# Will this change to a Trainium2 kernel pass its check?

The kernel runs 3 model parts in a row (vith, minicpm2, bitnet) on the 8 cores of one Trainium2 chip. It is written with Tile and Bass and kept as a source tree under src/, which a build step joins into one file. The check builds it, runs it in the instruction-level simulator with the race detector on, and compares the outputs with a reference. The source before the change passes.

## The change

~~~diff
--- a/src/bitnet/config.py
+++ b/src/bitnet/config.py
@@ -4,14 +4,14 @@
 HEADS = KV * GROUP
 QC, KC = D // 8, KV * E // 8
 QKV = QC + 2 * KC
+HALF, COLS = 64, (128, 128, 64)
 HIDDEN, HC, TILES = 3456, 432, 4
 PAIRS = MINE * KV
 SCALE = 0.088388348
-X1 = 1536
+X1, AGAIN = 1536, 1024
 SHARDS = {
     **{f"bitnet_w_{n}": (None, EIGHT) for n in ("q", "k", "v", "o", "gate", "up", "down")},
     "bitnet_k_past": (EIGHT, None, None, None), "bitnet_v_past": (EIGHT, None, None, None),
 }
-PACKED = [("bitnet_g_a", D), ("bitnet_g_m", D)]
-COLUMNS = [("bitnet_cos", 64, 64), ("bitnet_sin", 64, 64)]
+COLUMNS = [("bitnet_cos", 64, 64), ("bitnet_sin", 64, 64), ("bitnet_g_a", D, 128)]
 
--- a/src/bitnet/mlp.py
+++ b/src/bitnet/mlp.py
@@ -5,26 +5,31 @@
 from src.common.weave_cost import SOON, pe
 def up(k):
     k.stream.need("b.wg", "b.wu")
-    nc, hT = k.nc, k.kept["b.h2T"]
+    nc, (main, halves) = k.nc, k.kept["b.h2g"]
+    tiles = [main[:, r, BATCH * m : BATCH * m + BATCH] for r in range(8) for m in range(2)] + [halves[:, BATCH * (2 * i + 1) : BATCH * (2 * i + 2)] for i in range(4)]
     gate, upper = k.bank(FAST, [128, TILES, BATCH]), k.bank(FAST, [128, TILES, BATCH])
+    t, hidT = k.sbuf("b.gated", [128, TILES, BATCH], F32), k.sbuf("b.hidT", [128, TILES, BATCH])
+    parts = ((slice(0, 128), slice(0, TILES - 1)), (slice(0, HC % 128), slice(TILES - 1, TILES)))
     for ps, w in ((gate, k.kept["b.wg"]), (upper, k.kept["b.wu"])):
         for m in range(TILES):
             lo, hi = 128 * m, min(HC, 128 * m + 128)
             for f in range(KT):
-                nc.tensor.matmul(ps[: hi - lo, m, :], w[:, f, lo:hi], hT[:, f, :], start=f == 0, stop=f == KT - 1)
+                nc.tensor.matmul(ps[: hi - lo, m, :], w[:, f, lo:hi], tiles[f], start=f == 0, stop=f == KT - 1)
+        if ps is gate:
+            for part in parts:
+                r = k.kept["b.r2"][part[0], :].unsqueeze(1).to_broadcast([part[0].stop, part[1].stop - part[1].start, BATCH])
+                nc.vector.scalar_tensor_tensor(out=t[part], in0=gate[part], scalar=0.0, in1=r, op0=ALU.max, op1=ALU.mult)
+                nc.scalar.activation(out=t[part], in_=t[part], func=ACT.Square)
+                nc.vector.tensor_tensor(out=t[part], in0=t[part], in1=r, op=ALU.mult)
         yield pe(TILES * KT, BATCH)
-    r, t, hidT = k.sbuf("b.relu", [128, TILES, BATCH], F32), k.sbuf("b.gated", [128, TILES, BATCH], F32), k.sbuf("b.hidT", [128, TILES, BATCH])
-    for rows, tiles in ((slice(0, 128), slice(0, TILES - 1)), (slice(0, HC % 128), slice(TILES - 1, TILES))):
-        part = rows, tiles
-        nc.scalar.activation(out=r[part], in_=gate[part], func=ACT.Relu)
-        nc.vector.tensor_tensor(out=t[part], in0=r[part], in1=upper[part], op=ALU.mult)
-        nc.vector.tensor_tensor(out=hidT[part], in0=t[part], in1=r[part], op=ALU.mult)
+    for part in parts:
+        nc.vector.tensor_tensor(out=hidT[part], in0=t[part], in1=upper[part], op=ALU.mult)
     [hidg] = k.traffic.receive("f", [[128, 8, TILES * BATCH]])
     k.kept["b.hidg"] = hidg
     x, full = k.traffic.piece([hidg[:, :, : (TILES - 1) * BATCH], hidg[: HC % 128, :, (TILES - 1) * BATCH :]]), (TILES - 1) * BATCH
     x.gather(hidg[:, :, :full], hidT[:, : TILES - 1, :].rearrange("p m t -> p (m t)"), "R p c -> S p R c")
     x.gather(hidg[: HC % 128, :, full:], hidT[: HC % 128, TILES - 1, :], "R p c -> S p R c")
-    x.arrive(first=True)
+    x.arrive()
 def down(k):
     k.stream.need("b.wd")
     nc, hidg, w = k.nc, k.kept["b.hidg"], k.kept["b.wd"]
--- a/src/bitnet/norm.py
+++ b/src/bitnet/norm.py
@@ -1,26 +1,63 @@
 import concourse.bass as bass
 from src.bitnet import rows
-from src.bitnet.config import BATCH, D, KT, QC, X1
-from src.common import down, owner
-from src.common.group import FAST
+from src.bitnet.config import AGAIN, BATCH, COLS, D, HALF, KT, QC, X1
+from src.common import down, owner, transpose
+from src.common.group import FAST, place
+from src.common.kit import ALU, F32
 from src.common.weave import Wait
-from src.common.weave_cost import LANDED
+from src.common.weave_cost import LANDED, pe
 from src.minicpm2.config import CFG as MINICPM
+OWN = X1 // 128
+def _tile(x, f):
+    e, c = divmod(128 * f, X1 // 8)
+    n = min(128, X1 // 8 - c)
+    at = [X1 // 8 * place(e) + c] + [X1 // 8 * place(e + 1)] * (n < 128)
+    return [x[:, a : a + n] for a in at]
 def run(k):
-    nc, got, x = k.nc, k.traffic.slots["x"], k.sbuf("b.x", [128, D])
+    got = k.traffic.slots["x"]
     yield from down.sum_shares(k, MINICPM, FAST, k.kept["m.x1f"])
     k.traffic.receive("f", [])
     e = k.traffic.piece([got[:, :X1]])
     owner.gather_rows(e, got[:, :X1], k.kept["m.yf"][:, 0, :])
     e.arrive()
     yield Wait(LANDED)
+    x, gain = got[:BATCH, :X1], k.cols["bitnet_g_a"]
+    hT = k.kept["b.h1T"] = k.sbuf("b.h1T", [128, KT, BATCH])
+    rows.turn(k, [_tile(x, f) for f in range(8)], gain, hT, [(0, "dve"), (OWN, "dve")])
+    yield pe(8, BATCH)
+    rows.turn(k, [_tile(x, f) for f in range(8, OWN)], gain, hT, [(8, "act")])
+    yield pe(4, BATCH)
+def root(k):
+    x = k.traffic.slots["x"][:BATCH, :X1]
+    by, e = x.rearrange("t (j l c) -> t j l c", j=4, l=2), X1 // 8
+    rest = AGAIN - 5 * e
+    twice = [(by[:, :, 0, :], 2.0), (x[:, e : 2 * e], 2.0), (x[:, 3 * e : 3 * e + rest], 1.0)]
+    k.kept["b.r1"] = rows.root(k, ("b.ss", "b.j"), [by[:, 1:, 1, :]], twice)
+    yield 0.0
+def residual(k):
+    nc, x, got = k.nc, k.sbuf("b.x", [128, D]), k.traffic.slots["x"]
     to, from_ = owner.eighths(x[:BATCH, :X1], False), owner.eighths(got[:BATCH, :X1], True)
     nc.vector.tensor_copy(out=to[:, :, 0, :], in_=from_[:, :, 0, :])
     nc.scalar.copy(out=to[:, :, 1, :], in_=from_[:, :, 1, :])
-    nc.vector.tensor_copy(out=x[:BATCH, X1:], in_=x[:BATCH, : D - X1])
-    hT = k.kept["b.h1T"] = k.sbuf("b.h1T", [128, KT, BATCH])
-    yield from rows.turned_norm(k, ("b.ss", "b.hn"), x[:BATCH, :], k.packed["bitnet_g_a"], hT)
-    xres = k.kept["b.xres"] = k.sbuf("b.xres", [128, QC])
+    nc.vector.tensor_copy(out=x[:BATCH, X1:], in_=x[:BATCH, :AGAIN])
+    xres = k.sbuf("b.xres", [128, QC])
     pid = nc.scalar.partition_id()
     nc.scalar.dma_start(out=xres[:BATCH, :], in_=x[:BATCH, bass.ds(pid * QC, QC)])
+    yield 0.0
+    xT, xg, gain = k.sbuf("b.xT", [128, len(COLS), BATCH]), k.sbuf("b.xg", [128, len(COLS), BATCH]), k.kept["b.gain"]
+    ps = transpose.blocks(k, FAST, [xres[:BATCH, 128 * c : 128 * c + n] for c, n in enumerate(COLS)], rows=BATCH)
+    for c, n in enumerate(COLS):
+        nc.vector.tensor_copy(out=xT[:n, c, :], in_=ps[:n, c, :])
+        nc.vector.tensor_scalar(out=xg[:n, c, :], in0=ps[:n, c, :], scalar1=gain[:n, c : c + 1], scalar2=None, op0=ALU.mult)
+    k.kept.update({"b.xT": xT, "b.xg": xg})
+    yield 0.0
+def load_gain(k):
+    nc = k.nc
+    raw, out = k.sbuf("c.gain16", [128, len(COLS)]), k.sbuf("c.gain", [128, len(COLS)], F32)
+    mine = k.ins["bitnet_g_m"][:].rearrange("(r f) -> r f", r=8)[bass.ds(nc.gpsimd.partition_id(), 1), :].squeeze(0)
+    nc.gpsimd.memset(raw[:], 0.0)
+    nc.gpsimd.dma_start(out=raw[:, 0:2], in_=mine[: 2 * 128].rearrange("(m p) -> p m", p=128))
+    nc.gpsimd.dma_start(out=raw[:HALF, 2:3], in_=mine[2 * 128 :].rearrange("(m p) -> p m", p=HALF))
+    nc.gpsimd.tensor_copy(out=out[:], in_=raw[:])
+    k.kept["b.gain"] = out
 
--- a/src/bitnet/oproj.py
+++ b/src/bitnet/oproj.py
@@ -1,31 +1,51 @@
-from src.bitnet import rows
-from src.bitnet.config import BATCH, HEADS, KT, QC
+from src.bitnet.config import BATCH, COLS, D, HALF, HEADS, KT, QC
+from src.common import norms
 from src.common.group import FAST
-from src.common.kit import ALU, F32
+from src.common.kit import ACT, ALU, F32
 from src.common.weave import Wait
 from src.common.weave_cost import SOON, pe
 def run(k):
     k.stream.need("b.wo")
-    nc, w = k.nc, k.kept["b.wo"]
+    nc, w, gain = k.nc, k.kept["b.wo"], k.kept["b.gain"]
+    xT, xg = k.kept["b.xT"], k.kept["b.xg"]
     yield Wait(SOON)
-    mixo, half = k.sbuf("b.mixo", [128, HEADS, BATCH]), HEADS // 2
-    src = k.kept["b.mixg"][:].rearrange("p r (h j) -> p r h j", h=HEADS)
-    dst = mixo[:].rearrange("p h (r j) -> p r h j", r=8)
-    nc.vector.tensor_copy(out=dst[:, :, :half, :], in_=src[:, :, :half, :])
-    nc.scalar.copy(out=dst[:, :, half:, :], in_=src[:, :, half:, :])
-    ps = k.bank(FAST, [128, QC])
-    for f in range(KT):
-        nc.tensor.matmul(ps[:BATCH, :], mixo[:, f, :], w[:, f, :], start=f == 0, stop=f == KT - 1)
-    yield pe(KT, QC)
-    x1 = k.kept["b.x1"] = k.sbuf("b.x1", [128, QC], F32)
-    nc.vector.tensor_tensor(out=x1[:BATCH, :], in0=ps[:BATCH, :], in1=k.kept["b.xres"][:BATCH, :], op=ALU.add)
-    x1h = k.sbuf("b.x1h", [128, QC])
-    nc.scalar.copy(out=x1h[:BATCH, :], in_=x1[:BATCH, :])
-    [xg] = k.traffic.receive("f", [[128, 8, QC]])
-    e = k.traffic.piece([xg])
-    e.gather(xg[:BATCH, :, :], x1h[:BATCH, :], "R t c -> S t R c")
+    mix = k.kept["b.mixg"][:].rearrange("p r (h j) -> p r h j", h=HEADS)
+    ps, h = k.bank(FAST, [128, len(COLS), BATCH]), k.sbuf("b.h2", [128, len(COLS), BATCH])
+    main, halves = k.traffic.receive("f", [[128, 8, 2 * BATCH], [128, 9 * BATCH]])
+    k.kept["b.h2g"] = main, halves
+    e = k.traffic.piece([main, halves])
+    for c, n in enumerate(COLS):
+        for f in range(KT):
+            nc.tensor.matmul(ps[:n, c, :], w[:, f, 128 * c : 128 * c + n], mix[:, :, f, :], start=f == 0, stop=f == KT - 1)
+        nc.vector.scalar_tensor_tensor(out=h[:n, c, :], in0=ps[:n, c, :], scalar=gain[:n, c : c + 1], in1=xg[:n, c, :], op0=ALU.mult, op1=ALU.add)
+        if c == 1:
+            e.gather(main[:], h[:, :2, :].rearrange("p m t -> p (m t)"), "R p c -> S p R c")
+    by = lambda half: halves[HALF * half : HALF * half + HALF, BATCH * (1 - half) : BATCH * (9 - half)].rearrange("p (r t) -> p r t", r=8)
+    for half in range(2):
+        e.gather(by(half), h[:HALF, 2, :], "R p c -> S p R c")
     e.arrive()
-    yield Wait(SOON)
-    hT = k.kept["b.h2T"] = k.sbuf("b.h2T", [128, KT, BATCH])
-    yield from rows.turned_norm(k, ("b.ss2", "b.hm"), xg[:BATCH, :, :].rearrange("t r c -> t (r c)"), k.packed["bitnet_g_m"], hT)
+    yield pe(3 * KT, BATCH)
+    x1T, sq = k.sbuf("b.x1T", [128, len(COLS), BATCH], F32), k.sbuf("b.sq", [128, len(COLS), BATCH], F32)
+    for part in ((slice(0, 128), slice(0, 2)), (slice(0, HALF), slice(2, 3))):
+        nc.vector.tensor_tensor(out=x1T[part], in0=ps[part], in1=xT[part], op=ALU.add)
+        nc.scalar.activation(out=sq[part], in_=x1T[part], func=ACT.Square)
+    total, mine = k.bank(FAST, [1, BATCH]), k.sbuf("b.ss2", [1, BATCH], F32)
+    for c, n in enumerate(COLS):
+        nc.tensor.matmul(total[:], k.ones32[:n, 0:1], sq[:n, c, :], start=c == 0, stop=c == len(COLS) - 1)
+    nc.scalar.copy(out=mine[:1, :], in_=total[:])
+    got = k.traffic.sums
+    e = k.traffic.piece([got[:8, :BATCH]])
+    e.gather(got[:8, :BATCH], mine[:1, :], "R p c -> S (R p) c")
+    e.arrive()
+    ps, x1 = k.bank(FAST, [128, QC]), k.sbuf("b.x1", [128, QC], F32)
+    for c, n in enumerate(COLS):
+        nc.tensor.transpose(ps[:BATCH, 128 * c : 128 * c + n], x1T[:n, c, :], k.ident32[:n, :n])
+    nc.scalar.copy(out=x1[:BATCH, :], in_=ps[:BATCH, :])
+    k.kept["b.x1"] = x1
+def root(k):
+    ps, r = k.bank(FAST, [128, BATCH]), k.sbuf("b.r2", [128, BATCH], F32)
+    k.nc.tensor.matmul(ps[:], k.ones32[:8, :], k.traffic.sums[:8, :BATCH], start=True, stop=True)
+    norms.rstd(k, r[:], ps[:], scale=1.0 / D)
+    k.kept["b.r2"] = r
+    yield 0.0
 
--- a/src/bitnet/plan.py
+++ b/src/bitnet/plan.py
@@ -4,15 +4,14 @@
 REGIONS = [
     ("b.kn", PAIRS * 256, ("b.keys",)), ("b.kT", PAIRS * 256, attn), ("b.v", PAIRS * 256, attn), ("b.turn", 256, attn),
     *[(f"b.w{n}", KT * c * 2, qkv) for n, c in (("q", QC), ("kv", 2 * KC))], ("b.wo", KT * QC * 2, oproj), ("b.wg", KT * HC * 2, up), ("b.wu", KT * HC * 2, up), ("b.wd", 32 * QC * 2, down),
-    ("b.x", D * 2, norm), ("b.ss", 32, norm), ("b.hn", D * 2, norm), ("b.h1T", KT * BATCH * 2, qkv),
+    ("b.x", D * 2, ("b.res",)), ("b.ss", 32, qkv), ("b.ja", D, ("b.root",)), ("b.jd", D, ("b.root",)), ("b.h1T", KT * BATCH * 2, qkv),
     ("b.qkv", QKV * 2, attn),
     ("b.raw", 30 * MINE * 2, attn), ("b.q", NQ * 2, attn), ("b.kr", KV * MINE * 4, attn), ("b.prod", NQ * 2, attn), ("b.s", NQ * 4, attn),
     ("b.sm", 32, attn), *[(f"b.p{a}", 129 * 2, attn) for a in range(2)], *[(f"b.d{a}", 256, attn) for a in range(2)],
     ("b.pT", NQ * 2, attn), ("b.pv", NQ * 4, attn), ("b.mixT", NQ * 2, oproj),
-    ("b.mixo", HEADS * BATCH * 2, oproj),
-    ("b.xres", QC * 2, oproj), ("b.x1", QC * 4, down), ("b.x1h", QC * 2, oproj),
-    ("b.ss2", 32, oproj), ("b.hm", D * 2, oproj), ("b.h2T", KT * BATCH * 2, up),
-    ("b.relu", 4 * BATCH * 4, up), ("b.gated", 4 * BATCH * 4, up), ("b.hidT", 4 * BATCH * 2, down),
+    ("b.xres", QC * 2, ("b.res",)), ("b.xT", 3 * BATCH * 2, oproj), ("b.xg", 3 * BATCH * 2, oproj), ("b.h2", 3 * BATCH * 2, up), ("b.x1T", 3 * BATCH * 4, oproj),
+    ("b.sq", 3 * BATCH * 4, oproj), ("b.ss2", BATCH * 4, up), ("b.x1", QC * 4, down), ("b.r2", BATCH * 4, up),
+    ("b.gated", 4 * BATCH * 4, up), ("b.hidT", 4 * BATCH * 2, down),
     ("b.y", QC * 2, ("end",)),
 ]
 
--- a/src/bitnet/qkv.py
+++ b/src/bitnet/qkv.py
@@ -1,5 +1,6 @@
 from src.bitnet.config import BATCH, D, KC, KT, MINE, QC, QKV
 from src.common.group import FAST
+from src.common.kit import ACT, ALU
 from src.common.weave_cost import pe
 def run(k):
     k.stream.need("b.wq", "b.wkv")
@@ -14,7 +15,9 @@
             nc.tensor.matmul(to, hT[:, f, :], w[:, f, :], start=f == 0, stop=f == KT - 1)
         at += w.shape[2]
     yield pe(KT, QKV)
-    nc.vector.tensor_copy(out=qkv[:BATCH, :], in_=ps[:BATCH, :])
+    r = k.kept["b.r1"]
+    nc.vector.tensor_scalar(out=qkv[:BATCH, :QC], in0=ps[:BATCH, :QC], scalar1=r, scalar2=None, op0=ALU.mult)
+    nc.scalar.activation(out=qkv[:BATCH, QC:], in_=ps[:BATCH, QC:], func=ACT.Copy, scale=r)
     x, at = k.traffic.piece(got), 0
     for t, n in zip(got, (QC, KC, KC)):
         x.scatter(t[:MINE, :].rearrange("j (r f) -> j r f", r=8), qkv[:BATCH, at : at + n], "R (S j) f -> S j R f")
--- a/src/bitnet/rows.py
+++ b/src/bitnet/rows.py
@@ -1,30 +1,37 @@
-from src.bitnet.config import BATCH, D, KT
-from src.common import norms, transpose
+from src.bitnet.config import BATCH, D
+from src.common import norms
 from src.common.group import FAST
-from src.common.kit import ACT, ALU, F32
-from src.common.weave import Wait
-from src.common.weave_cost import pe
-HALF = D // 2
-def turned_norm(k, names, x, gain, dst):
-    nc = k.nc
-    ss, hn = names
-    t, h = k.sbuf(ss, [128, 4], F32), k.sbuf(hn, [128, D])
-    lo, hi = slice(0, HALF), slice(HALF, D)
-    norms.square_sum(k, t[:BATCH, 0:1], x[:, lo], h[:BATCH, lo])
-    nc.vector.tensor_tensor_reduce(out=h[:BATCH, hi], in0=x[:, hi], in1=x[:, hi], scale=1.0, scalar=0.0, op0=ALU.mult, op1=ALU.add, accum_out=t[:BATCH, 1:2])
-    nc.vector.tensor_tensor(out=t[:BATCH, 2:3], in0=t[:BATCH, 0:1], in1=t[:BATCH, 1:2], op=ALU.add)
-    r = t[:BATCH, 3:4]
-    norms.rstd(k, r, t[:BATCH, 2:3], scale=1.0 / D)
-    nc.vector.tensor_scalar(out=h[:BATCH, lo], in0=x[:, lo], scalar1=r, scalar2=None, op0=ALU.mult)
-    nc.scalar.activation(out=h[:BATCH, hi], in_=x[:, hi], func=ACT.Copy, scale=r)
-    yield Wait(1.5)
-    for first, n in ((0, 8), (8, 4), (12, 8)):
-        ps = transpose.blocks(k, FAST, [h[:BATCH, f : D : KT] for f in range(first, first + n)], rows=BATCH)
-        if n == 4:
-            for f in range(first, first + n):
-                nc.scalar.activation(out=dst[:, f, :], in_=ps[:, f - first, :], func=ACT.Copy, scale=gain[:, f : f + 1])
+from src.common.kit import ACT, ALU, BF16, F32
+def turn(k, parts, gain, dst, places):
+    nc, n = k.nc, len(parts)
+    ps = k.bank(FAST, [128, n, BATCH], BF16)
+    for j, runs in enumerate(parts):
+        for i, run in enumerate(runs):
+            m = run.shape[1]
+            nc.tensor.transpose(ps[m * i : m * i + m, j, :], run, k.ident[:BATCH, :BATCH])
+    for at, engine in places:
+        if engine == "act":
+            for j in range(n):
+                nc.scalar.activation(out=dst[:, at + j, :], in_=ps[:, j, :], func=ACT.Copy, scale=gain[:, at + j : at + j + 1])
         else:
-            by = gain[:, first : first + n].unsqueeze(2).to_broadcast([128, n, BATCH])
-            nc.vector.tensor_tensor(out=dst[:, first : first + n, :], in0=ps[:], in1=by, op=ALU.mult)
-        yield pe(n, BATCH)
+            by = gain[:, at : at + n].unsqueeze(2).to_broadcast([128, n, BATCH])
+            nc.vector.tensor_tensor(out=dst[:, at : at + n, :], in0=ps[:], in1=by, op=ALU.mult)
+def root(k, names, on_act, on_dve):
+    nc, (s, junk) = k.nc, names
+    n = len(on_act) + len(on_dve)
+    t = k.sbuf(s, [128, n + 2], F32)
+    size = lambda part: part.shape[1:] if len(part.shape) > 2 else (1, part.shape[1])
+    for j, part in enumerate(on_act):
+        a, b = size(part)
+        to = k.sbuf(f"{junk}a", [128, D // 2])[:BATCH, : a * b]
+        norms.square_sum(k, t[:BATCH, j : j + 1], part, to.rearrange("t (a b) -> t a b", a=a) if len(part.shape) > 2 else to)
+    for j, (part, factor) in enumerate(on_dve, len(on_act)):
+        a, b = size(part)
+        to = k.sbuf(f"{junk}d", [128, D // 2])[:BATCH, : a * b]
+        to = to.rearrange("t (a b) -> t a b", a=a) if len(part.shape) > 2 else to
+        nc.vector.tensor_tensor_reduce(out=to, in0=part, in1=part, scale=factor, scalar=0.0, op0=ALU.mult, op1=ALU.add, accum_out=t[:BATCH, j : j + 1])
+    total, r = t[:BATCH, n : n + 1], t[:BATCH, n + 1 : n + 2]
+    nc.vector.tensor_reduce(out=total, in_=t[:BATCH, :n], axis=norms.AXIS.X, op=ALU.add)
+    norms.rstd(k, r, total, scale=1.0 / D)
+    return r
 
--- a/src/bitnet/weights.py
+++ b/src/bitnet/weights.py
@@ -1,8 +1,8 @@
 from src.common.stream import Load
 KEYS = [Load("b.kn", "keys", "bitnet_k_past", beside=("b.kT",))]
 LOADS = [
-    Load("b.wq", "packed", "bitnet_w_q"), Load("b.wkv", "packed", "bitnet_w_k", "bitnet_w_v"),
+    Load("b.wq", "natural", "bitnet_w_q"), Load("b.wkv", "natural", "bitnet_w_k", "bitnet_w_v"),
     Load("b.v", "values", "bitnet_v_past"), Load("b.wo", "natural", "bitnet_w_o"),
-    Load("b.wg", "packed", "bitnet_w_gate"), Load("b.wu", "packed", "bitnet_w_up"), Load("b.wd", "by_core", "bitnet_w_down"),
+    Load("b.wg", "paired", "bitnet_w_gate"), Load("b.wu", "paired", "bitnet_w_up"), Load("b.wd", "by_core", "bitnet_w_down"),
 ]
 
--- a/src/common/consts.py
+++ b/src/common/consts.py
@@ -22,6 +22,8 @@
     nc = k.nc
     k.ident32 = k.sbuf("c.ident32", [128, 128], F32)
     nc.vector.tensor_copy(out=k.ident32[:], in_=k.ident[:])
+    k.ones32 = k.sbuf("c.ones32", [128, 128], F32)
+    nc.vector.memset(k.ones32[:], 1.0)
     k.swap = k.sbuf("c.swap", [128, 128])
     for j in range(4):
         nc.vector.tensor_copy(out=k.swap[:, 32 * j : 32 * j + 32], in_=k.ident[:, 32 * (j ^ 1) : 32 * (j ^ 1) + 32])
--- a/src/common/exchange.py
+++ b/src/common/exchange.py
@@ -1,18 +1,21 @@
 from contextlib import contextmanager
+from src.common.kit import F32
 CHIP = [list(range(8))]
-PIECES, SENDS = 38, 28
+PIECES, SENDS = 39, 12
 HELD_BACK = 9
 SLOTS = {"f": (7680, 6144), "m": (6144, 6144), "l": (3072, 3072)}
 HELD = {"x": 3072}
+SUMS = 384
 WHOLE = {"v": (512, 1280), "m": (512, 1536)}
 _BYTES = {**{f"{c}{n}": size for c, sizes in SLOTS.items() for n, size in enumerate(sizes)}, **HELD}
-REGIONS = [(f"x.{name}", size, ("end",)) for name, size in _BYTES.items()]
+REGIONS = [*[(f"x.{name}", size, ("end",)) for name, size in _BYTES.items()], ("x.sums", SUMS, ("end",))]
 class Traffic:
     def __init__(self, k):
         self.k, self.taken, self.open, self.turn = k, 0, [], dict.fromkeys(SLOTS, 1)
         self.slots = {name: k.sbuf(f"x.{name}", [128, size // 2]) for name, size in _BYTES.items()}
         self.whole = {name: k.nc.dram_tensor(f"{name}_whole", list(shape), k.bf16, addr_space="Shared") for name, shape in WHOLE.items()}
-        self.outs = [*(t[:] for t in self.slots.values()), *(t[:, :] for t in self.whole.values())]
+        self.sums = k.sbuf("x.sums", [128, SUMS // 4], F32)
+        self.outs = [*(t[:] for t in self.slots.values()), self.sums[:], *(t[:, :] for t in self.whole.values())]
     def receive(self, chain, shapes):
         self.turn[chain] = turn = 1 - self.turn[chain]
         views, at = [], 0
@@ -29,18 +32,17 @@
     def piece(self, outs):
         one = Piece(self.k, self.handle, self.handle.sems[self.taken], self.handle.sems[PIECES + self.taken % SENDS], list(outs))
         self.taken += 1
+        self._settle([p for p in self.open if p.sent is one.sent] or self.open[: len(self.open) - HELD_BACK + 1])
         self.open.append(one)
-        if len(self.open) > HELD_BACK:
-            self.open.pop(0).settle()
         return one
+    def _settle(self, pieces):
+        for one in pieces:
+            one.settle()
+        self.open = [one for one in self.open if one not in pieces]
     def give_back(self, regions):
-        late = [one for one in self.open if any(one.reads(r) for r in regions)]
-        for one in late:
-            one.settle()
-        self.open = [one for one in self.open if one not in late]
+        self._settle([one for one in self.open if any(one.reads(r) for r in regions)])
     def close(self):
-        for one in self.open:
-            one.settle()
+        self._settle(self.open)
 class Piece:
     def __init__(self, k, handle, landed, sent, outs):
         self.k, self.handle, self.landed, self.sent, self.outs = k, handle, landed, sent, outs
--- a/src/common/norms.py
+++ b/src/common/norms.py
@@ -1,4 +1,4 @@
-from src.common.kit import ACT, ALU, EXP, F32
+from src.common.kit import ACT, ALU, AXIS, EXP, F32
 def rstd(k, out, var, scale=1.0):
     k.tables(EXP)
     k.nc.scalar.activation(out=out, in_=var, func=ACT.Ln, scale=scale, bias=k.eps[: out.shape[0], :])
--- a/src/common/stream.py
+++ b/src/common/stream.py
@@ -39,13 +39,28 @@
             parts.append((t[:, at : at + full, :], src[: 128 * full, :].rearrange("(m p) c -> p m c", p=128)))
             parts.append((t[:rest, at + full : at + full + 1, :], src[128 * full :, :].unsqueeze(1)))
         return t, parts
+    def paired(self, region, name):
+        w = self.k.ins[name]
+        part = w.shape[0] // 8
+        t = self._tile(region, [128, w.shape[0] // 128, w.shape[1]])
+        parts = [(t[:, 2 * r : 2 * r + 2, :], w[part * r : part * r + 256, :].rearrange("(m p) c -> p m c", p=128)) for r in range(8)]
+        for half in range(2):
+            src = w[:, :].rearrange("(i r f) c -> r f i c", r=2, f=part)[half, 256:, :, :]
+            parts.append((t[64 * half : 64 * half + 64, 16:, :], src))
+        return t, parts
     def keys(self, region, name):
         rows = self.k.ins[name][:, :, :, :].rearrange("j h s e -> (j h s) e")
         return self._whole(region, rows.rearrange("(m p r) e -> p m (r e)", p=128, r=2))
     def values(self, region, name):
         return self._whole(region, self.k.ins[name][:, :, :, :].rearrange("j h s e -> s (j h) e"))
-    def natural(self, region, name, rows=128):
-        return self._whole(region, self.k.ins[name][:, :].rearrange("(t p) c -> p t c", p=rows))
+    def natural(self, region, *names, rows=128):
+        from_, at, parts = [self.k.ins[n] for n in names], 0, []
+        t = self._tile(region, [128, from_[0].shape[0] // rows, sum(w.shape[1] for w in from_)])
+        for w in from_:
+            n = w.shape[1]
+            parts += self._by_tiles(t[:rows, :, at : at + n], w[:, :].rearrange("(t p) c -> p t c", p=rows))
+            at += n
+        return t, parts
     def packed(self, region, *names):
         from_, at, parts = [self.k.ins[n] for n in names], 0, []
         t = self._tile(region, [128, from_[0].shape[0] // 128, sum(w.shape[1] for w in from_)])
--- a/src/schedule.py
+++ b/src/schedule.py
@@ -30,12 +30,11 @@
 SHARDS = {**v_config.SHARDS, **m_config.SHARDS, **b_config.SHARDS}
 COLUMNS = [*v_config.COLUMNS, *b_config.COLUMNS]
 OWN_ROWS = [*v_config.OWN_ROWS, *m_config.OWN_ROWS]
-PACKED = b_config.PACKED
 OWN_BYTES = 2 * sum(n // 8 for _, n in OWN_ROWS)
 ALWAYS = [("c.ident", 256), ("c.ident32", 512), ("c.ones", 256), ("c.cols", 512), ("c.eps", 32), ("c.masks", 512), ("c.swap", 256),
-          ("c.unit", 512), ("c.own", OWN_BYTES), ("c.widen", 10 * 256), ("c.packed", 4 * sum(n // 128 for _, n in PACKED))]
+          ("c.unit", 512), ("c.own", OWN_BYTES), ("c.widen", 10 * 256), ("c.ones32", 512), ("c.gain", 16)]
 LONG = ["b.turn", "m.turn", "m.q", "m.k", "m.v", *[f"v.{n}{g.tag}" for g in GROUPS for n in ("mz", "xres")], "v.qk", "v.v"]
-FIRST = [("c.cols16", 256), ("c.eighths", OWN_BYTES), ("c.spread", 256), ("c.packed16", 2 * sum(n // 128 for _, n in PACKED))]
+FIRST = [("c.cols16", 256), ("c.eighths", OWN_BYTES), ("c.spread", 256), ("c.gain16", 8)]
 REGIONS = [*[(n, b, ("end",)) for n, b in ALWAYS], *[(n, b, ("prepare",)) for n, b in FIRST], *v_plan.REGIONS, *m_plan.REGIONS, *b_plan.REGIONS, *exchange.REGIONS]
 def _start(k):
     k.packed = {}
@@ -47,7 +46,7 @@
     v_weights.load_residual(k)
     columns = consts.load_columns(k, "c.cols", COLUMNS, k.nc.gpsimd)
     m_rotation.load(k)
-    k.packed.update(consts.packed_columns(k, "c.packed", PACKED, k.nc.gpsimd))
+    b_norm.load_gain(k)
     for g in GROUPS:
         owner.blank_mix(k, v_config.CFG, g)
     m_rotation.spread(k)
@@ -84,6 +83,7 @@
 def _out(c, g):
     return f"out.{c.tag}{g.tag}", down.deliver, (c, g)
 V, M = v_config.CFG, m_config.CFG
+ROOTS = [("b.root", b_norm.root, ()), ("b.res", b_norm.residual, ()), ("b.root2", b_oproj.root, ())]
 SIDE = [("prepare", _prepare, ()), ("turns", _prepare_rotations, ()), ("b.keys", b_cache.turn, ())]
 OUTS = [_out(c, g) for c in (V, M) for g in GROUPS]
 STORES = [("to.v", down.store, (V, GROUPS, 0)), *[(f"to.m{g.tag}", down.store, (M, (g,), 1)) for g in GROUPS]]
@@ -105,17 +105,17 @@
   m.in.l m.qkv.m
 b.norm:2
   m.att.m m.qkv.l m.att.l:5
-b.norm:1 ~4 b.norm +b.v
-b.qkv
+b.norm b.root +b.v
+b.qkv b.res:1
   m.att.l +b.wo m.mid.m out.vf out.vm out.vl
 b.attn
-  m.mid.l +b.wg +b.wu +b.wd m.mlp.m:4 out.mf to.v to.mf
-b.oproj:3
-  m.mlp.m:5 m.mlp.l:7
-b.oproj b.up
-  m.mlp.m m.mlp.l m.out.m out.mm to.mm
+  m.mid.l +b.wg +b.wu +b.wd b.res m.mlp.m:4 out.mf to.v to.mf
+b.oproj
+  m.mlp.m:5 m.mlp.l:5
+b.root2 b.up
+  m.mlp.m m.mlp.l
 b.down
-  m.out.l out.ml to.b to.ml
+  m.out.m out.mm to.mm m.out.l out.ml to.b to.ml
 """
 def _chain(k, stages):
     return [(stage, partial(function, k, *args)) for stage, function, args in stages]
@@ -126,5 +126,5 @@
     with k.tc.manual_schedule(), exchange.traffic(k):
         _start(k)
         over("start")
-        follow(ORDER, [_chain(k, c) for c in (LEAD, _fill(MIDDLE), _fill(LAST), SIDE, OUTS, STORES)], over, k.stream.load, partial(warm.up, k, g=FAST))
+        follow(ORDER, [_chain(k, c) for c in (LEAD, _fill(MIDDLE), _fill(LAST), SIDE, ROOTS, OUTS, STORES)], over, k.stream.load, partial(warm.up, k, g=FAST))
 
~~~

## Review

The diff sets SENDS from 28 to 12 and PIECES from 38 to 39 in src/common/exchange.py. How do Piece.gather, arrive and settle use the landed and sent semaphores?

~~~text
$ cat -n src/common/exchange.py | sed -n '1,80p'
1	from contextlib import contextmanager
2	CHIP = [list(range(8))]
3	PIECES, SENDS = 38, 28
4	HELD_BACK = 9
5	SLOTS = {"f": (7680, 6144), "m": (6144, 6144), "l": (3072, 3072)}
6	HELD = {"x": 3072}
7	WHOLE = {"v": (512, 1280), "m": (512, 1536)}
8	_BYTES = {**{f"{c}{n}": size for c, sizes in SLOTS.items() for n, size in enumerate(sizes)}, **HELD}
9	REGIONS = [(f"x.{name}", size, ("end",)) for name, size in _BYTES.items()]
10	class Traffic:
11	    def __init__(self, k):
12	        self.k, self.taken, self.open, self.turn = k, 0, [], dict.fromkeys(SLOTS, 1)
13	        self.slots = {name: k.sbuf(f"x.{name}", [128, size // 2]) for name, size in _BYTES.items()}
14	        self.whole = {name: k.nc.dram_tensor(f"{name}_whole", list(shape), k.bf16, addr_space="Shared") for name, shape in WHOLE.items()}
15	        self.outs = [*(t[:] for t in self.slots.values()), *(t[:, :] for t in self.whole.values())]
16	    def receive(self, chain, shapes):
17	        self.turn[chain] = turn = 1 - self.turn[chain]
18	        views, at = [], 0
19	        for shape in shapes:
20	            n = 1
21	            for m in shape[1:]:
22	                n *= m
23	            view = self.slots[f"{chain}{turn}"][:, at : at + n]
24	            views.append(view if len(shape) == 2 else view.rearrange("p (a b) -> p a b", a=shape[1]))
25	            at += (n + 15) // 16 * 16
26	        return views
27	    def slot_of(self, view):
28	        return next(t for t in self.slots.values() if t[:].tensor.name == view.tensor.name)
29	    def piece(self, outs):
30	        one = Piece(self.k, self.handle, self.handle.sems[self.taken], self.handle.sems[PIECES + self.taken % SENDS], list(outs))
31	        self.taken += 1
32	        self.open.append(one)
33	        if len(self.open) > HELD_BACK:
34	            self.open.pop(0).settle()
35	        return one
36	    def give_back(self, regions):
37	        late = [one for one in self.open if any(one.reads(r) for r in regions)]
38	        for one in late:
39	            one.settle()
40	        self.open = [one for one in self.open if one not in late]
41	    def close(self):
42	        for one in self.open:
43	            one.settle()
44	class Piece:
45	    def __init__(self, k, handle, landed, sent, outs):
46	        self.k, self.handle, self.landed, self.sent, self.outs = k, handle, landed, sent, outs
47	        self.due, self.sources, self.each = 0, [], k.nc.gpsimd.remote_dma_broadcast_local_sem_inc
48	    def _send(self, out, in_, **word):
49	        self.due += self.handle.remote_dma_broadcast_einops(out, in_, remote_sem=self.landed, local_sem=self.sent, **word)
50	        self.sources.append(in_)
51	    def gather(self, out, in_, pattern, **sizes):
52	        self._send(out, in_, repeat=pattern, sizes=sizes or None)
53	    def scatter(self, out, in_, pattern, **sizes):
54	        self._send(out, in_, rearrange=pattern, sizes=sizes or None)
55	    def arrive(self, first=False):
56	        self.handle.wait_inc(self.landed, self.due, acquire=self.outs, block_collective=first)
57	    def settle(self):
58	        self.handle.wait_inc(self.sent, len(self.sources) * self.each, acquire_for_writing=self.sources, block_collective=True)
59	    def reads(self, region):
60	        return any(s.tensor.name.startswith(region.replace(".", "_") + "_") for s in self.sources)
61	@contextmanager
62	def traffic(k):
63	    k.traffic = Traffic(k)
64	    with k.tc.collective(replica_groups=CHIP, shared_outs=k.traffic.outs, sems=PIECES + SENDS) as k.traffic.handle:
65	        yield
66	        k.traffic.close()
~~~

Line 30 of src/common/exchange.py takes the sent semaphore by self.taken modulo SENDS, and line 58 waits on it for the sum of one piece. The diff also edits ORDER in src/schedule.py. What does ORDER hold before the change?

~~~text
$ cat -n src/schedule.py | sed -n '77,129p'
77	def _fill(g):
78	    t, a = g.tag, (g,)
79	    return [
80	        (f"v.att.{t}", v_attention.run, a), (f"v.mid.{t}", v_mid.run, a), (f"v.mlp.{t}", v_mlp.run, a), (f"m.in.{t}", m_enter.run, a),
81	        (f"m.qkv.{t}", m_qkv.run, a), (f"m.att.{t}", m_attention.run, a), (f"m.mid.{t}", m_mid.run, a), (f"m.mlp.{t}", m_mlp.run, a),
82	        (f"m.out.{t}", m_mlp.out, a),
83	    ]
84	def _out(c, g):
85	    return f"out.{c.tag}{g.tag}", down.deliver, (c, g)
86	V, M = v_config.CFG, m_config.CFG
87	SIDE = [("prepare", _prepare, ()), ("turns", _prepare_rotations, ()), ("b.keys", b_cache.turn, ())]
88	OUTS = [_out(c, g) for c in (V, M) for g in GROUPS]
89	STORES = [("to.v", down.store, (V, GROUPS, 0)), *[(f"to.m{g.tag}", down.store, (M, (g,), 1)) for g in GROUPS]]
90	LOADS = [*v_weights.LOADS, *b_weights.KEYS, *m_weights.LOADS, *b_weights.LOADS]
91	ORDER = """
92	v.att.f:2 ~3 v.att.f:2 ~1 v.att.f:2 ~1 v.att.f
93	  v.att.m:5 v.att.l:3 v.att.m:1 prepare v.att.m:5 v.att.l:1 turns v.att.m v.att.l
94	v.mid.f:3 ~1 v.mid.f:1 ~2 v.mid.f
95	  +m.wa +m.wb +m.wv +b.kn ~4 v.mid.m:5 ~1 v.mid.m
96	v.mlp.f
97	  v.mid.l:4 ~1 v.mid.l +m.wo v.mlp.m:6
98	m.in.f
99	  b.keys +m.wg +m.wu v.mlp.m:2
100	m.qkv.f m.att.f
101	  v.mlp.m v.mlp.l:6 +m.wdown
102	m.mid.f:3 ~1 m.mid.f
103	  v.mlp.l +b.wq +b.wkv m.in.m
104	m.mlp.f
105	  m.in.l m.qkv.m
106	b.norm:2
107	  m.att.m m.qkv.l m.att.l:5
108	b.norm:1 ~4 b.norm +b.v
109	b.qkv
110	  m.att.l +b.wo m.mid.m out.vf out.vm out.vl
111	b.attn
112	  m.mid.l +b.wg +b.wu +b.wd m.mlp.m:4 out.mf to.v to.mf
113	b.oproj:3
114	  m.mlp.m:5 m.mlp.l:7
115	b.oproj b.up
116	  m.mlp.m m.mlp.l m.out.m out.mm to.mm
117	b.down
118	  m.out.l out.ml to.b to.ml
119	"""
120	def _chain(k, stages):
121	    return [(stage, partial(function, k, *args)) for stage, function, args in stages]
122	def run(k):
123	    def over(stage):
124	        k.arena.over(stage, k.traffic.give_back)
125	    k.arena.reserve([n for n, *_ in (*exchange.REGIONS, *ALWAYS)] + LONG)
126	    with k.tc.manual_schedule(), exchange.traffic(k):
127	        _start(k)
128	        over("start")
129	        follow(ORDER, [_chain(k, c) for c in (LEAD, _fill(MIDDLE), _fill(LAST), SIDE, OUTS, STORES)], over, k.stream.load, partial(warm.up, k, g=FAST))
~~~

Regions carry a byte size and one or more last stages. How does src/common/arena.py place them, and who may share bytes?

~~~text
$ cat -n src/common/arena.py | sed -n '1,48p'
1	from concourse import mybir
2	USABLE = 206 * 1024
3	BANK = 2048
4	class Arena:
5	    def __init__(self, pool, regions):
6	        self.pool, self.count, self.peak = pool, 0, 0
7	        self.live = {}
8	        self.size = {name: (size + 31) // 32 * 32 for name, size, _ in regions}
9	        self.open = {name: {*last} for name, _, last in regions}
10	        assert len(self.size) == len(regions), "a region is listed twice"
11	    def _place(self, size, top):
12	        taken = sorted(self.live.values())
13	        gaps, at = [], 0
14	        for o, n in [*taken, (USABLE, 0)]:
15	            if o - at >= size:
16	                gaps.append((at, o))
17	            at = max(at, o + n)
18	        assert gaps, f"no room for {size} bytes in {sorted((o, n, r) for r, (o, n) in self.live.items())}"
19	        if top:
20	            return min(gaps, key=lambda g: (g[1] - g[0], -g[1]))[1] - size
21	        return gaps[0][0]
22	    def reserve(self, regions, top=False):
23	        for r in sorted(regions, key=lambda r: -self.size[r]) if top else regions:
24	            self.live[r] = (self._place(self.size[r], top), self.size[r])
25	    def tile(self, region, shape, dtype, top=False):
26	        need = 2 if dtype == mybir.dt.bfloat16 else 4
27	        for n in shape[1:]:
28	            need *= n
29	        assert need <= self.size[region], f"{region}: {need} bytes in {self.size[region]}"
30	        if region not in self.live:
31	            self.live[region] = (self._place(self.size[region], top), self.size[region])
32	            self.peak = max(self.peak, sum(n for _, n in self.live.values()))
33	        self.count += 1
34	        return self.pool.tile([128, *shape[1:]], dtype, name=f"{region.replace('.', '_')}_{self.count}", offset=self.live[region][0])
35	    def over(self, stage, before):
36	        mine = [r for r in self.live if stage in self.open[r]]
37	        for region in mine:
38	            self.open[region].discard(stage)
39	        free = [r for r in mine if not self.open[r]]
40	        before(free)
41	        for region in free:
42	            del self.live[region]
43	class Banks:
44	    def __init__(self, pool):
45	        self.pool, self.count = pool, 0
46	    def tile(self, bank, shape, dtype):
47	        self.count += 1
48	        return self.pool.tile(shape, dtype, name=f"bank{bank}_{self.count}", offset=bank * BANK)
~~~

The new ORDER has b.res:1 and a new chain ROOTS. How does follow in src/common/weave.py step the chains, and when is a stage over?

~~~text
$ cat -n src/common/weave.py | sed -n '1,32p'
1	class Wait:
2	    def __init__(self, us):
3	        self.us = us
4	class _Chain:
5	    def __init__(self, stages, over):
6	        self.stages, self.over, self.steps = list(stages), over, None
7	    @property
8	    def name(self):
9	        return self.stages[0][0] if self.stages else None
10	    def write(self, count):
11	        if self.steps is None:
12	            self.steps = self.stages[0][1]()
13	        for n, _ in enumerate(self.steps, 1):
14	            if n == count:
15	                return
16	        assert count is None, f"{self.name} has fewer pieces"
17	        self.steps = None
18	        self.over(self.stages.pop(0)[0])
19	def follow(order, chains, over, load, warm):
20	    chains = [_Chain(c, over) for c in chains]
21	    for word in order.split():
22	        if word[0] == "+":
23	            load(word[1:])
24	            continue
25	        if word[0] == "~":
26	            warm(int(word[1:]))
27	            continue
28	        name, _, count = word.partition(":")
29	        at = [c for c in chains if c.name == name]
30	        assert at, f"{name} is not next: {[c.name for c in chains]}"
31	        at[0].write(int(count) if count else None)
32	    assert not any(c.stages for c in chains), f"not written: {[c.stages for c in chains]}"
~~~

The new norm code uses place from src/common/group.py and k.bank. Which banks does the FAST group hold, and what does place return?

~~~text
$ cat -n src/common/group.py | sed -n '1,27p'
1	from dataclasses import dataclass
2	HEADS = ("hbm", "core_a", "core_b")
3	EIGHT = ("core_a", "core_b", "hbm")
4	def place(eighth):
5	    return 2 * (eighth % 4) + eighth // 4
6	@dataclass(frozen=True)
7	class Group:
8	    tag: str
9	    tiles: tuple
10	    banks: tuple
11	    @property
12	    def n(self):
13	        return len(self.tiles)
14	    @property
15	    def leads(self):
16	        return self.tag == "f"
17	    @property
18	    def first(self):
19	        return self.tiles[0]
20	    @property
21	    def tokens(self):
22	        return 128 * len(self.tiles)
23	ALL = Group("a", (0, 1, 2, 3), (0, 1, 2, 3, 4, 5, 6, 7))
24	FAST = Group("f", (0,), (0, 1, 2))
25	MIDDLE = Group("m", (1, 2), (3, 4, 5))
26	LAST = Group("l", (3,), (6, 7))
27	GROUPS = (FAST, MIDDLE, LAST)
~~~

The new norm code reads got in the order that owner.gather_rows writes. What layout do gather_rows and eighths use?

~~~text
$ cat -n src/common/owner.py | sed -n '1,48p'
1	from src.common.kit import ALU, F32
2	from src.common.weave_cost import pe
3	def blank_mix(k, c, g):
4	    t = k.kept[f"{c.tag}.mz{g.tag}"] = k.sbuf(f"{c.tag}.mz{g.tag}", [128, c.kt, g.n, 48])
5	    k.nc.gpsimd.memset(t[:], 0.0)
6	def turn(k, c, out, rows):
7	    k.nc.vector.transpose(out=out.rearrange("p (l b) u -> p b l u", l=2), in_=rows.rearrange("p (e b) -> p b e", b=c.nb))
8	def send_mix(k, c, g, mix):
9	    [mixg] = k.traffic.receive(g.tag, [[128, g.n, c.e]])
10	    k.kept[f"{c.tag}.mixg{g.tag}"] = mixg
11	    x = k.traffic.piece([mixg])
12	    x.scatter(mixg[:], mix[:], "R (S u) i f -> S (R u) i f")
13	    x.arrive()
14	def turned_mix(k, c, g):
15	    mz, mixg = k.kept[f"{c.tag}.mz{g.tag}"], k.kept[f"{c.tag}.mixg{g.tag}"]
16	    for t in range(g.n):
17	        turn(k, c, mz[:, :, t, 16:32], mixg[:, t, :])
18	    return mz
19	def output_product(k, c, g, mz, w, residual, sums=None):
20	    nc = k.nc
21	    x1 = k.kept[f"{c.tag}.x1{g.tag}"] = k.sbuf(f"{c.tag}.x1{g.tag}", [128, g.n, c.e], F32)
22	    for t in range(g.n):
23	        ps = k.bank(g, [128, c.e])
24	        for f in range(c.kt):
25	            for half in range(2):
26	                for j in range(4):
27	                    at = c.e * (4 * half + j)
28	                    first, last = f == half == 0, f == c.kt - 1 and half == 1
29	                    nc.tensor.matmul(ps[32 * j : 32 * j + 32, :], mz[:, f, t, 16 - 16 * half : 48 - 16 * half], w[:, f, at : at + c.e], start=first, stop=last)
30	        kw = {} if sums is None else {"accum_out": sums[:, t : t + 1]}
31	        nc.vector.scalar_tensor_tensor(out=x1[:, t, :], in0=ps[:], scalar=c.branch, in1=residual[:, t, :], op0=ALU.mult, op1=ALU.add, **kw)
32	        yield pe(8 * c.kt, 40)
33	def gather_turned(k, c, g, name, t, h):
34	    key = f"{c.tag}.{name}g{g.tag}"
35	    if t == 0:
36	        [k.kept[key]] = k.traffic.receive(g.tag, [[128, g.n * 8, c.kt * 16]])
37	    hT = k.sbuf(f"{c.tag}.{name}T{g.tag}{t}", [128, c.kt, 16])
38	    turn(k, c, hT[:], h)
39	    out = k.kept[key][:, 8 * t : 8 * t + 8, :]
40	    x = k.traffic.piece([out])
41	    x.gather(out, hT[:].rearrange("p f u -> p (f u)"), "R p c -> S p R c")
42	    x.arrive()
43	def tokens(g, gathered, f):
44	    return gathered[:, :, 16 * f : 16 * f + 16]
45	def gather_rows(x, out, rows):
46	    x.gather(out, rows, "R (o u) f -> S (R u) (o f)", o=8)
47	def eighths(rows, in_place_order):
48	    return rows.rearrange("t (j l c) -> t j l c" if in_place_order else "t (l j c) -> t j l c", j=4, l=2)
~~~

The weave shows that stages step by yields, and arena.over frees regions only after settle. In up the change drops first=True, and piece settles earlier. Where does lib define wait_inc?

~~~text
$ grep -rnE 'block_collective|def wait_inc|acquire_for_writing' lib/concourse
(library or docs, not printed)
~~~

The grep listed, among others, a definition of wait_inc in tile.py and a line of open_sends.py. Which rules does tile.py set for block_collective and semaphore reuse?

~~~text
$ cat -n lib/concourse/tile.py | sed -n '600,679p'
(library or docs, not printed)
~~~

By tile.py, no further send may go on a local_sem slot after a wait_inc on it that Pool does not execute. Lines 727 onward of tile.py hold wait_inc itself. What does it execute, and what holds the later words of the collective?

~~~text
$ cat -n lib/concourse/tile.py | sed -n '727,806p'
(library or docs, not printed)
~~~

The slice in the new piece can settle a piece early. Which lines in src/bitnet send, receive, arrive, multiply on the PE or hold sizes?

~~~text
$ grep -rnE 'traffic|gather|scatter|arrive|tensor\.(matmul|transpose)|^[A-Z_, 0-9]+ = ' src/bitnet
src/bitnet/norm.py:10:    nc, got, x = k.nc, k.traffic.slots["x"], k.sbuf("b.x", [128, D])
src/bitnet/norm.py:12:    k.traffic.receive("f", [])
src/bitnet/norm.py:13:    e = k.traffic.piece([got[:, :X1]])
src/bitnet/norm.py:14:    owner.gather_rows(e, got[:, :X1], k.kept["m.yf"][:, 0, :])
src/bitnet/norm.py:15:    e.arrive()
src/bitnet/config.py:2:D, KT, BATCH, MINE = 2560, 20, 96, 12
src/bitnet/config.py:3:KV, GROUP, E = 5, 4, 128
src/bitnet/config.py:4:HEADS = KV * GROUP
src/bitnet/config.py:5:QC, KC = D // 8, KV * E // 8
src/bitnet/config.py:6:QKV = QC + 2 * KC
src/bitnet/config.py:7:HIDDEN, HC, TILES = 3456, 432, 4
src/bitnet/config.py:8:PAIRS = MINE * KV
src/bitnet/config.py:9:SCALE = 0.088388348
src/bitnet/config.py:10:X1 = 1536
src/bitnet/config.py:11:SHARDS = {
src/bitnet/config.py:15:PACKED = [("bitnet_g_a", D), ("bitnet_g_m", D)]
src/bitnet/config.py:16:COLUMNS = [("bitnet_cos", 64, 64), ("bitnet_sin", 64, 64)]
src/bitnet/mlp.py:14:                nc.tensor.matmul(ps[: hi - lo, m, :], w[:, f, lo:hi], hT[:, f, :], start=f == 0, stop=f == KT - 1)
src/bitnet/mlp.py:22:    [hidg] = k.traffic.receive("f", [[128, 8, TILES * BATCH]])
src/bitnet/mlp.py:24:    x, full = k.traffic.piece([hidg[:, :, : (TILES - 1) * BATCH], hidg[: HC % 128, :, (TILES - 1) * BATCH :]]), (TILES - 1) * BATCH
src/bitnet/mlp.py:25:    x.gather(hidg[:, :, :full], hidT[:, : TILES - 1, :].rearrange("p m t -> p (m t)"), "R p c -> S p R c")
src/bitnet/mlp.py:26:    x.gather(hidg[: HC % 128, :, full:], hidT[: HC % 128, TILES - 1, :], "R p c -> S p R c")
src/bitnet/mlp.py:27:    x.arrive(first=True)
src/bitnet/mlp.py:37:        nc.tensor.matmul(ps[:BATCH, :], hidg[:rows, r, BATCH * m : BATCH * m + BATCH], w[:rows, t, :], start=n == 0, stop=n == 8 * TILES - 1)
src/bitnet/mlp.py:41:    [k.kept["b.yg"]] = [yg] = k.traffic.receive("f", [[128, 8, QC]])
src/bitnet/mlp.py:42:    x = k.traffic.piece([yg])
src/bitnet/mlp.py:43:    x.gather(yg[:BATCH, :, :], y[:BATCH, :], "R t c -> S t R c")
src/bitnet/mlp.py:44:    x.arrive()
src/bitnet/rows.py:7:HALF = D // 2
src/bitnet/plan.py:2:NQ = HEADS * MINE
src/bitnet/plan.py:4:REGIONS = [
src/bitnet/attention.py:7:NQ = HEADS * MINE
src/bitnet/attention.py:8:HALF = NQ // 2
src/bitnet/attention.py:20:    nc.tensor.matmul(ps[:], k.kept["b.turn"][:], raw[:, : 25 * MINE], start=True, stop=True)
src/bitnet/attention.py:35:            nc.tensor.matmul(_of_pair(sT, h, j), kT[:, 128 * (KV * j + h) : 128 * (KV * j + h) + 128], _of_pair(q, h, j), start=True, stop=True)
src/bitnet/attention.py:42:        nc.tensor.transpose(logits[:HALF, a, :128], s32[:, rows], k.ident32[:])
src/bitnet/attention.py:43:        nc.tensor.matmul(logits[:HALF, a, 128:129], prod[:, rows], k.ones[:, 0:1], start=True, stop=True)
src/bitnet/attention.py:62:        nc.tensor.matmul(both[:, 0, rows], probs[a][:HALF, :128], ds[a][:HALF, :HALF], start=True, stop=True)
src/bitnet/attention.py:63:        nc.tensor.matmul(both[:, 1, rows], probs[a][:HALF, 128:129].to_broadcast([HALF, 128]), ds[a][:HALF, :HALF], start=True, stop=True)
src/bitnet/attention.py:73:            nc.tensor.matmul(_of_pair(mix, h, j), v[:, KV * j + h, :], _of_pair(pT, h, j), start=True, stop=True)
(56 lines in all)
~~~

The stage b.norm runs sum_shares first, and its yields fix the counts in ORDER. How many yields does it hold, and where does deliver send?

~~~text
$ cat -n src/common/down.py | sed -n '1,51p'
1	from src.common import owner
2	from src.common.kit import ALU
3	from src.common.weave import Wait
4	from src.common.weave_cost import BIG, LANDED, pe
5	def scatter_shares(k, c, g, hid, w):
6	    got = k.kept[f"{c.tag}.got{g.tag}"] = k.traffic.receive(g.tag, [[128, 8, c.e]] * g.n)
7	    for n, i in enumerate(g.tiles):
8	        part = k.sbuf(f"{c.tag}.part{i}", [128, c.d])
9	        chains = []
10	        for j in range(4):
11	            pairs = []
12	            for m in range(c.tiles):
13	                columns = w[: c.rows, m, :].rearrange("p (l j c) -> p j l c", l=2, j=4)[:, j]
14	                pairs.append((hid[: c.rows, m, 128 * n : 128 * n + 128], columns))
15	            chains.append((slice(2 * c.e * j, 2 * c.e * (j + 1)), pairs))
16	        for two in (chains[:2], chains[2:]):
17	            k.pipeline.columns(f"{c.tag}_down", two, [k.bank(g, [128, 2 * c.e]) for _ in two], part, [hid, w])
18	            yield pe(2 * c.tiles, 2 * c.e)
19	        x = k.traffic.piece([got[n]])
20	        x.scatter(got[n][:], part[:], "R (S u) (o f) -> S (o u) R f", o=8)
21	        x.arrive()
22	    yield Wait(LANDED if g.leads else BIG)
23	def sum_shares(k, c, g, x1):
24	    nc, got = k.nc, k.kept[f"{c.tag}.got{g.tag}"]
25	    y = k.kept[f"{c.tag}.y{g.tag}"] = k.sbuf(f"{c.tag}.y{g.tag}", [128, g.n, c.e])
26	    for t in range(g.n):
27	        ps = k.bank(g, [128, c.e])
28	        for r in range(8):
29	            nc.tensor.matmul(ps[:], k.ident[:], got[t][:, r, :], start=r == 0, stop=r == 7)
30	        nc.vector.scalar_tensor_tensor(out=y[:, t, :], in0=ps[:], scalar=c.branch, in1=x1[:, t, :], op0=ALU.mult, op1=ALU.add)
31	        yield pe(8, c.e)
32	    k.kept[f"{c.tag}.summed{g.tag}"] = True
33	def deliver(k, c, g):
34	    k.stream.need(f"{c.tag}.summed{g.tag}")
35	    y, rows = k.kept[f"{c.tag}.y{g.tag}"], _rows(k, c, g)
36	    x = k.traffic.piece([rows])
37	    for t in range(g.n):
38	        owner.gather_rows(x, rows[128 * t : 128 * t + 128, :], y[:, t, :])
39	    x.arrive()
40	    yield 0.0
41	def store(k, c, groups, n):
42	    if "pid" not in k.kept:
43	        k.kept["pid"] = k.nc.sync.partition_id()
44	    with k.tc.If(k.kept["pid"] == 0):
45	        for g in groups:
46	            to, from_ = owner.eighths(k.outs[n][128 * g.first : 128 * g.first + g.tokens, :], False), owner.eighths(_rows(k, c, g), True)
47	            for l in range(2):
48	                k.nc.sync.dma_start(out=to[:, :, l, :], in_=from_[:, :, l, :])
49	    yield 0.0
50	def _rows(k, c, g):
51	    return k.traffic.whole[c.tag][128 * g.first : 128 * g.first + g.tokens, :]
~~~

down.py shows one yield in sum_shares for the FAST group, so b.norm:2 and b.norm fit the new generator's four yields. Lines of src/bitnet/attention.py decide when the slot that oproj reads as mixg is filled and when the old slot was read. How does attention receive and send?

~~~text
$ cat -n src/bitnet/attention.py | sed -n '9,81p'
9	def _of_pair(ap, h, j):
10	    first = GROUP * MINE * h + j
11	    return ap[:, first : first + MINE * (GROUP - 1) + 1 : MINE]
12	def _rotated(k):
13	    nc, (qg, kg, vg) = k.nc, k.kept["b.qkvg"]
14	    blocks = [t[:MINE, E * h : E * h + E] for t, n in ((qg, HEADS), (kg, KV), (vg, KV)) for h in range(n)]
15	    pt = transpose.blocks(k, FAST, blocks, rows=MINE)
16	    raw = k.kept["b.raw"] = k.sbuf("b.raw", [128, 30 * MINE])
17	    nc.vector.tensor_copy(out=raw[:], in_=pt[:].rearrange("p h j -> p (h j)"))
18	    yield pe(30, MINE)
19	    ps = k.bank(FAST, [128, 25 * MINE])
20	    nc.tensor.matmul(ps[:], k.kept["b.turn"][:], raw[:, : 25 * MINE], start=True, stop=True)
21	    q, kr, prod = k.sbuf("b.q", [128, NQ]), k.sbuf("b.kr", [128, KV, MINE], F32), k.sbuf("b.prod", [128, NQ])
22	    nc.vector.tensor_copy(out=q[:], in_=ps[:, :NQ])
23	    nc.scalar.copy(out=kr[:].rearrange("p h j -> p (h j)"), in_=ps[:, NQ:])
24	    per = lambda t: t.rearrange("p (h g j) -> p h g j", h=KV, g=GROUP)
25	    nc.vector.tensor_tensor(out=per(prod[:]), in0=per(ps[:, :NQ]), in1=kr[:].unsqueeze(2).to_broadcast([128, KV, GROUP, MINE]), op=ALU.mult)
26	    return q, prod
27	def run(k):
28	    k.stream.need("b.kT")
29	    nc, kT = k.nc, k.kept["b.kT"]
30	    yield Wait(SOON)
31	    q, prod = yield from _rotated(k)
32	    sT = k.bank(FAST, [128, NQ])
33	    for h in range(KV):
34	        for j in range(MINE):
35	            nc.tensor.matmul(_of_pair(sT, h, j), kT[:, 128 * (KV * j + h) : 128 * (KV * j + h) + 128], _of_pair(q, h, j), start=True, stop=True)
36	    s32 = k.sbuf("b.s", [128, NQ], F32)
37	    nc.vector.tensor_copy(out=s32[:], in_=sT[:])
38	    yield pe(60, 4)
39	    logits = k.bank(FAST, [128, 2, 129])
40	    for a in range(2):
41	        rows = slice(HALF * a, HALF * a + HALF)
42	        nc.tensor.transpose(logits[:HALF, a, :128], s32[:, rows], k.ident32[:])
43	        nc.tensor.matmul(logits[:HALF, a, 128:129], prod[:, rows], k.ones[:, 0:1], start=True, stop=True)
44	    st = k.sbuf("b.sm", [128, 8], F32)
45	    most, bias, total, inv = (st[:HALF, 2 * j : 2 * j + 2] for j in range(4))
46	    nc.vector.tensor_reduce(out=most, in_=logits[:HALF, :, :], axis=AXIS.X, op=ALU.max, negate=True)
47	    nc.vector.tensor_scalar(out=bias, in0=most, scalar1=SCALE, scalar2=None, op0=ALU.mult)
48	    probs, ds = [], []
49	    for a in range(2):
50	        p = k.sbuf(f"b.p{a}", [128, 129])
51	        k.tables(EXP)
52	        nc.scalar.activation(out=p[:HALF, :], in_=logits[:HALF, a, :], func=ACT.Exp, scale=SCALE, bias=bias[:, a : a + 1], accum_out=total[:, a : a + 1])
53	        probs.append(p)
54	    nc.vector.reciprocal(out=inv, in_=total)
55	    for a in range(2):
56	        d = k.sbuf(f"b.d{a}", [128, 128])
57	        nc.vector.tensor_scalar(out=d[:HALF, :HALF], in0=k.ident[:HALF, :HALF], scalar1=inv[:, a : a + 1], scalar2=None, op0=ALU.mult)
58	        ds.append(d)
59	    both = k.bank(FAST, [128, 2, NQ])
60	    for a in range(2):
61	        rows = slice(HALF * a, HALF * a + HALF)
62	        nc.tensor.matmul(both[:, 0, rows], probs[a][:HALF, :128], ds[a][:HALF, :HALF], start=True, stop=True)
63	        nc.tensor.matmul(both[:, 1, rows], probs[a][:HALF, 128:129].to_broadcast([HALF, 128]), ds[a][:HALF, :HALF], start=True, stop=True)
64	    pT, pv = k.sbuf("b.pT", [128, NQ]), k.sbuf("b.pv", [128, NQ], F32)
65	    nc.vector.tensor_copy(out=pT[:], in_=both[:, 0, :])
66	    own = k.kept["b.raw"][:, 25 * MINE :].rearrange("p (h j) -> p h j", h=KV).unsqueeze(2).to_broadcast([128, KV, GROUP, MINE])
67	    per = lambda t: t.rearrange("p (h g j) -> p h g j", h=KV, g=GROUP)
68	    nc.vector.tensor_tensor(out=per(pv[:]), in0=per(both[:, 1, :]), in1=own, op=ALU.mult)
69	    k.stream.need("b.v")
70	    v, mix = k.kept["b.v"], k.bank(FAST, [128, NQ])
71	    for h in range(KV):
72	        for j in range(MINE):
73	            nc.tensor.matmul(_of_pair(mix, h, j), v[:, KV * j + h, :], _of_pair(pT, h, j), start=True, stop=True)
74	    yield pe(60, 4)
75	    mixT = k.sbuf("b.mixT", [128, NQ])
76	    nc.vector.tensor_tensor(out=mixT[:], in0=mix[:], in1=pv[:], op=ALU.add)
77	    [mixg] = k.traffic.receive("f", [[128, 8, NQ]])
78	    k.kept["b.mixg"] = mixg
79	    x = k.traffic.piece([mixg])
80	    x.gather(mixg[:], mixT[:], "R p c -> S p R c")
81	    x.arrive()
~~~

The bitnet attention sends one piece, gathered at once, into the slot opposite to qkvg.

## Verdict

1. The change scales after the matmuls instead of before, reads the x slot and mixg directly, sends h2 turned, exchanges float32 sums, and cuts the sent semaphores to 12.
2. Sent counts: Piece.settle is an executing wait, and the new piece settles an open piece with the same semaphore first. The negative slice with five to seven open pieces settles early; no piece is opened between another's opening and its sends in the code read.
3. Slots: main and halves need (1536 + 864) * 2 = 4800 bytes and fit f0 or f1. hidg replaces mixg in a peer only after halves from that peer, whose sends follow its matmuls on mixg. This does not need the dropped first=True.
4. Layout: halves block 2i + 1 holds core 2i on partitions 0 to 63 and core 2i + 1 on 64 to 127, as paired loads the rows. The root counts 5 * 192 + 64 = 1024 columns twice.
5. Lifetimes: b.x and b.xres last to b.res, b.ss to b.qkv, b.h2 and b.ss2 to b.up; give_back settles sources before reuse. FAST banks rotate over three, and up holds two.
6. Stage pieces: b.norm yields four times, enough for 2 and the rest.
7. Open: the two-byte strided DMA in load_gain, and the exact arena peak with fragmentation. Both weigh most and likely hold, since the arrays are small.

Forecast: passes.

## The check

~~~text
tile_stack_vith_minicpm2_bitnet.py: 45 modules, 1680 lines
Relative error of output 0 in the simulator: 3.727e-03
Relative error of output 1 in the simulator: 4.155e-03
Relative error of output 2 in the simulator: 7.010e-03
1 passed
~~~

## What the pass rests on

The check passed, with relative errors from 3.727e-03 to 7.010e-03. In the changed src/bitnet/oproj.py, which lines announce the sums of squares, and what stands between them and their reader in root?

~~~text
$ cat -n src/bitnet/oproj.py | sed -n '1,51p'
1	from src.bitnet.config import BATCH, COLS, D, HALF, HEADS, KT, QC
2	from src.common import norms
3	from src.common.group import FAST
4	from src.common.kit import ACT, ALU, F32
5	from src.common.weave import Wait
6	from src.common.weave_cost import SOON, pe
7	def run(k):
8	    k.stream.need("b.wo")
9	    nc, w, gain = k.nc, k.kept["b.wo"], k.kept["b.gain"]
10	    xT, xg = k.kept["b.xT"], k.kept["b.xg"]
11	    yield Wait(SOON)
12	    mix = k.kept["b.mixg"][:].rearrange("p r (h j) -> p r h j", h=HEADS)
13	    ps, h = k.bank(FAST, [128, len(COLS), BATCH]), k.sbuf("b.h2", [128, len(COLS), BATCH])
14	    main, halves = k.traffic.receive("f", [[128, 8, 2 * BATCH], [128, 9 * BATCH]])
15	    k.kept["b.h2g"] = main, halves
16	    e = k.traffic.piece([main, halves])
17	    for c, n in enumerate(COLS):
18	        for f in range(KT):
19	            nc.tensor.matmul(ps[:n, c, :], w[:, f, 128 * c : 128 * c + n], mix[:, :, f, :], start=f == 0, stop=f == KT - 1)
20	        nc.vector.scalar_tensor_tensor(out=h[:n, c, :], in0=ps[:n, c, :], scalar=gain[:n, c : c + 1], in1=xg[:n, c, :], op0=ALU.mult, op1=ALU.add)
21	        if c == 1:
22	            e.gather(main[:], h[:, :2, :].rearrange("p m t -> p (m t)"), "R p c -> S p R c")
23	    by = lambda half: halves[HALF * half : HALF * half + HALF, BATCH * (1 - half) : BATCH * (9 - half)].rearrange("p (r t) -> p r t", r=8)
24	    for half in range(2):
25	        e.gather(by(half), h[:HALF, 2, :], "R p c -> S p R c")
26	    e.arrive()
27	    yield pe(3 * KT, BATCH)
28	    x1T, sq = k.sbuf("b.x1T", [128, len(COLS), BATCH], F32), k.sbuf("b.sq", [128, len(COLS), BATCH], F32)
29	    for part in ((slice(0, 128), slice(0, 2)), (slice(0, HALF), slice(2, 3))):
30	        nc.vector.tensor_tensor(out=x1T[part], in0=ps[part], in1=xT[part], op=ALU.add)
31	        nc.scalar.activation(out=sq[part], in_=x1T[part], func=ACT.Square)
32	    total, mine = k.bank(FAST, [1, BATCH]), k.sbuf("b.ss2", [1, BATCH], F32)
33	    for c, n in enumerate(COLS):
34	        nc.tensor.matmul(total[:], k.ones32[:n, 0:1], sq[:n, c, :], start=c == 0, stop=c == len(COLS) - 1)
35	    nc.scalar.copy(out=mine[:1, :], in_=total[:])
36	    got = k.traffic.sums
37	    e = k.traffic.piece([got[:8, :BATCH]])
38	    e.gather(got[:8, :BATCH], mine[:1, :], "R p c -> S (R p) c")
39	    e.arrive()
40	    ps, x1 = k.bank(FAST, [128, QC]), k.sbuf("b.x1", [128, QC], F32)
41	    for c, n in enumerate(COLS):
42	        nc.tensor.transpose(ps[:BATCH, 128 * c : 128 * c + n], x1T[:n, c, :], k.ident32[:n, :n])
43	    nc.scalar.copy(out=x1[:BATCH, :], in_=ps[:BATCH, :])
44	    k.kept["b.x1"] = x1
45	def root(k):
46	    ps, r = k.bank(FAST, [128, BATCH]), k.sbuf("b.r2", [128, BATCH], F32)
47	    k.nc.tensor.matmul(ps[:], k.ones32[:8, :], k.traffic.sums[:8, :BATCH], start=True, stop=True)
48	    norms.rstd(k, r[:], ps[:], scale=1.0 / D)
49	    k.kept["b.r2"] = r
50	    yield 0.0
~~~

Lines 37 to 39 of src/bitnet/oproj.py announce the sums with got[:8, :BATCH] as the acquired buffer, and line 47 reads those eight rows on the tensor engine. Does the check fail once the announcement names mixg instead, with the sends and counts unchanged?

The piece at line 37 names the sums buffer, so its wait_inc makes the later matmul at line 47 of root wait until the sums of all eight cores have landed. The sums reach this buffer by remote sends, so local program order does not cover them. With mixg named instead, the counts stay correct, but the matmul has no stated wait for these arrivals. It should read rows that a peer's send writes without order, which the race detector should report as a data race.

~~~diff
--- a/src/bitnet/oproj.py
+++ b/src/bitnet/oproj.py
@@ -34,7 +34,7 @@
         nc.tensor.matmul(total[:], k.ones32[:n, 0:1], sq[:n, c, :], start=c == 0, stop=c == len(COLS) - 1)
     nc.scalar.copy(out=mine[:1, :], in_=total[:])
     got = k.traffic.sums
-    e = k.traffic.piece([got[:8, :BATCH]])
+    e = k.traffic.piece([k.kept["b.mixg"]])
     e.gather(got[:8, :BATCH], mine[:1, :], "R p c -> S (R p) c")
     e.arrive()
     ps, x1 = k.bank(FAST, [128, QC]), k.sbuf("b.x1", [128, QC], F32)
~~~

The build should succeed, and the simulator likely stops with RaceCondition between the remote write of x_sums and the matmul at line 47 of src/bitnet/oproj.py, or with an uninitialized read of x_sums there.

~~~text
tile_stack_vith_minicpm2_bitnet.py: 45 modules, 1680 lines
E   concourse.bass_interp.WorkerRaceCondition: Worker process crashed during simulation: 4 (exit code 1), 6 (exit code 1), 7 (exit code 1), 8 (exit code 1)
E   Worker 4 raised bass_rust.RaceCondition: Multi-core race on x_sums_8_109: prior op issued by core 3, current op issued by core 3 (detected on core 3)
E   READ(x_sums_8_109) without proper synchronization with prior op WRITE(x_sums_8_109) that updates collective_31_88 to 2, but this READ only waited on collective_31_88 >= 0.
E   Prior Instruction I-3857 :  PL RemoteDMABroadcastHostgenTriggerAnt wait:S[Activation_88]>=134 out=[dt.float32@x_sums_8_109_set:[[96, 8], [1, 96]]] in=[dt.float32@b_ss2_245_3852_set:[[96, 1], [1, 96]]] contiguous_bytes=384 remote_sem=145 remote_sem_name=collective_31_88 local_sem_update=SyncUpdate(sync_type='semaphore', id=160, ant_name='collective_46_88', update_mode='sem-add-imm', update_value=16, update_reg=None) src_stride_d=0 src_stride_i=0 src_stride_j=0 dst_stride_s=262144 dst_stride_i=0 dst_stride_j=0 dim_i=1 dim_j=1 dst_shared=False cce=0 cce_dtype=0 replica_group_size=8 port_peer_only=False  layer=timed_kernel
E   Current Instruction I-4043 :  PE Matmult wait:S[Activation_88]>=134 out=[dt.float32@bank2_217_4041_set:[[96, 128], [1, 96]]] in=[dt.float32@x_sums_8_109_set:[[96, 8], [1, 96]], dt.float32@c_ones32_63_716_set:[[128, 8], [1, 128]]] start_tensor_calc=True stop_tensor_calc=True tile_size=(32, 128) tile_position=(0, 0)  update:S[PE_88]++1 layer=timed_kernel
E   Prior WRITE AP: PhysicalAccessPattern(ap=[[96, 1], [1, 96]], offset=288, dtype=dt.float32, dynamic_ap_info=None, memref='x_sums_8_109', memsetref='x_sums_8_109_set', shape_register=None, bass_ap=None)
E   Current READ AP: PhysicalAccessPattern(ap=[[96, 8], [1, 96]], offset=0, dtype=dt.float32, dynamic_ap_info=None, memref='x_sums_8_109', memsetref='x_sums_8_109_set', shape_register=None, bass_ap=None)
E   Shadow view of prior WRITE:2928
E   Shadow view of current READ:2953
E   Prior Instruction Traceback:
E     File "test_sim_stack_vith_minicpm2_bitnet.py", line 1161, in test_tile_stack_vith_minicpm2_bitnet
E       _rtest()
E     File "test_sim_stack_vith_minicpm2_bitnet.py", line 867, in test_tile_stack_vith_minicpm2_bitnet
E       _ret = tile_stack_vith_minicpm2_bitnet_kernel(tc, ins, outs)
E     File "src/main.py:13, in tile_stack_vith_minicpm2_bitnet_kernel
E       schedule__run(k)
E     File "src/schedule.py:129, in schedule__run
E       common_weave__follow(schedule__ORDER, [schedule___chain(k, c) for c in (schedule__LEAD, schedule___fill(common_group__MIDDLE), schedule___fill(common_group__LAST), schedule__SIDE, schedule__ROOTS, schedule__OUTS, schedule__STORES)], over, k.stream.load, schedule__partial(common_warm__up, k, g=common_group__FAST))
E     File "src/common/weave.py:31, in common_weave__follow
E       at[0].write(int(count) if count else None)
E     File "src/common/weave.py:13, in write
E       for n, _ in enumerate(self.steps, 1):
E     File "src/bitnet/oproj.py:38, in bitnet_oproj__run
E       e.gather(got[:8, :bitnet_config__BATCH], mine[:1, :], "R p c -> S (R p) c")
E     File "src/common/exchange.py:54, in gather
E       self._send(out, in_, repeat=pattern, sizes=sizes or None)
E     File "src/common/exchange.py:51, in _send
E       self.due += self.handle.remote_dma_broadcast_einops(out, in_, remote_sem=self.landed, local_sem=self.sent, **word)
E     File "concourse/tile.py", line 989, in remote_dma_broadcast_einops
E     File "concourse/bass.py", line 830, in remote_dma_broadcast_einops
E   Current Instruction Traceback:
E     File "test_sim_stack_vith_minicpm2_bitnet.py", line 1161, in test_tile_stack_vith_minicpm2_bitnet
E       _rtest()
E     File "test_sim_stack_vith_minicpm2_bitnet.py", line 867, in test_tile_stack_vith_minicpm2_bitnet
E       _ret = tile_stack_vith_minicpm2_bitnet_kernel(tc, ins, outs)
E     File "src/main.py:13, in tile_stack_vith_minicpm2_bitnet_kernel
E       schedule__run(k)
E     File "src/schedule.py:129, in schedule__run
...
E     File "src/bitnet/oproj.py:47, in bitnet_oproj__root
E       k.nc.tensor.matmul(ps[:], k.ones32[:8, :], k.traffic.sums[:8, :bitnet_config__BATCH], start=True, stop=True)
E   caused by RuntimeError: in instruction I-4043: OpDebugInfo(OpDebugInfoData { op_name: None, tensorizer_id: None, filename: Some("tile_stack_vith_minicpm2_bitnet.py"), lineno: Some(806), bass_funcname: Some("bitnet_oproj__root"), kernel_name: Some("test_tile_stack_vith_minicpm2_bitnet:timed_kernel"), 
E   (The other workers' errors are in this exception's `raised`, and on stderr.)
1 failed
~~~

## Why

In src/bitnet/oproj.py the piece for the sums of squares names got[:8, :BATCH], the rows of x_sums that its gather fills, and arrive in src/common/exchange.py passes them as acquire. The matmul in root, which reads those rows, therefore waits for the arrivals. With b.mixg named instead, and the send unchanged, worker 4 raised RaceCondition: the matmul read x_sums having waited only on collective_31_88 >= 0, while the prior write, issued by core 3, updates that semaphore to 2. This isolates one buffer choice; no run isolates the 12 sent semaphores, the slot reuse or the new region lifetimes. The pieces printed from the source before the change name the buffers their sends fill, and that kernel passed, as did the changed one; the run in which the sums piece named another buffer failed.

Read before the verdict: src/common/exchange.py:1-80, src/schedule.py:77-129, src/common/arena.py:1-48, src/common/weave.py:1-32, src/common/group.py:1-27, src/common/owner.py:1-48, lib/concourse/tile.py:600-679, lib/concourse/tile.py:727-806, src/common/down.py:1-51, src/bitnet/attention.py:9-81.
